# Will this change to a Trainium2 kernel pass its check?

The kernel runs 3 model parts in a row (fnetb, mingru, cerebras) on the 8 cores of one Trainium2 chip. It is written with Tile and Bass and kept as a source tree under src/, which a build step joins into one file. The check builds it, runs it in the instruction-level simulator with the race detector on, and compares the outputs with a reference. The source before the change passes.

## The change

~~~diff
--- a/src/common/banks.py
+++ b/src/common/banks.py
@@ -5,7 +5,7 @@
 COLUMNS = 0
 FLIP = (3, 2)
 MLP, FNETB_OUT, MLP_OUT = (0, 1, 2, 3), (6, 7), (4, 5)
-GATES, GATES_EARLY = (0, 1, 2, 3, 4, 5), (6, 7)
+GATES, GATES_EARLY = (0, 1, 2, 3, 4), (6, 7)
 OUT, OUT_FLIP = (4, 5), (2, 3)
 KEYS = (6, 7, 2, 3)
 CHAIN = (0, 1, 2, 3)
--- a/src/common/consts.py
+++ b/src/common/consts.py
@@ -38,7 +38,13 @@
             nc.vector.memset(table[:], 0.0)
         at = 0
         for name, n, length in columns:
-            nc.scalar.dma_start(out=self.coltab[at : at + n, 0:length], in_=ins[name].rearrange("(n f) -> n f", n=n))
+            if isinstance(n, tuple):
+                spans, n = n, len(n)
+                for i, (first, count) in enumerate(spans):
+                    spot = self.coltab[at + i : at + i + 1, 0:count]
+                    nc.scalar.dma_start(out=spot, in_=ins[name][first : first + count].unsqueeze(0))
+            else:
+                nc.scalar.dma_start(out=self.coltab[at : at + n, 0:length], in_=ins[name].rearrange("(n f) -> n f", n=n))
             self.where[name] = (at, n, length)
             at += n
         assert at <= 128
--- a/src/mingru/config.py
+++ b/src/mingru/config.py
@@ -1,10 +1,11 @@
 from src.common.layer import EIGHT
 D, CH, FF, EPS = 768, 192, 2048, 1e-6
-KD, KF, P, NB = D // 128, FF // 128, 96, 2
+KD, KF = D // 128, FF // 128
+BLOCKS = ((128, 64), (0, 128))
 CHUNKS = 2
 PER = KF // CHUNKS
 SHARDS = {"mingru_w_y": (None, EIGHT), "mingru_w_u": (None, EIGHT), "mingru_w_f": (None, EIGHT), "mingru_b_u": (EIGHT,), "mingru_b_f": (EIGHT,)}
-COLUMNS = [("mingru_b_u", 2, 96), ("mingru_b_f", 2, 96), ("mingru_g_m", 6, 128)]
+COLUMNS = [("mingru_b_u", BLOCKS, 128), ("mingru_b_f", BLOCKS, 128), ("mingru_g_m", 6, 128)]
 LANES = [("mingru_g_a", 6)]
 ROW_PARTS = [[("mingru_b_o", 0, D)]]
 
--- a/src/mingru/flow.py
+++ b/src/mingru/flow.py
@@ -2,9 +2,8 @@
 from src.common.norm import ACT
 from src.common.rows import EARLY
 from src.mingru import gates, mlp
-from src.mingru.config import NB
 def scan(env):
-    gates.bias(env)
+    gates.prepare(env)
     gates.gates(env)
     norm.table(env, ACT.Sqrt)
 def rest(env, between):
--- a/src/mingru/gates.py
+++ b/src/mingru/gates.py
@@ -2,26 +2,31 @@
 from src.common import banks, exchange, pe
 from src.common.pipeline import Pipeline
 from src.common.rows import blocks, places
-from src.mingru.config import KD, NB, P
+from src.mingru.config import BLOCKS, KD
 ALU = mybir.AluOpType
 ACT = mybir.ActivationFunctionType
-def bias(env):
-    env.nc.vector.tensor_scalar(env.arena["m.bf"][:], env.consts.col("mingru_b_f"), 1.5, 0.5, ALU.add, ALU.mult)
-    env.nc.vector.tensor_scalar(env.arena["m.bu"][:], env.consts.col("mingru_b_u"), -1.0, None, ALU.mult)
+def prepare(env):
+    a, nc = env.arena, env.nc
+    nc.vector.tensor_scalar(a["m.bf"][:], env.consts.col("mingru_b_f"), 1.5, 0.5, ALU.add, ALU.mult)
+    nc.vector.tensor_scalar(a["m.bu"][:], env.consts.col("mingru_b_u"), -1.0, None, ALU.mult)
+    first, n = BLOCKS[0]
+    for i, w in enumerate("fy"):
+        nc.vector.tensor_copy(a["m.wfy"][:, :, i, :], a[f"m.w{w}"][:, :, first : first + n])
 class Columns:
     def __init__(self, env, p, i, b, n, shape, before):
         a, slot = env.arena, i % 2
         self.env, self.p, self.i, self.b, self.n, self.shape = env, p, i, b, n, shape
         self.last, self.same = [*before, None, None][:2]
-        self.keep, self.side, self.trail = (a[f"m.{t}{slot}"][:, b, 0:n] for t in ("keep", "side", "trail"))
-        self.feed = a["m.feed"][:, b, 0:n]
+        self.p_ = slice(0, BLOCKS[b][1])
+        self.keep, self.side, self.trail = (a[f"m.{t}{slot}"][self.p_, b, 0:n] for t in ("keep", "side", "trail"))
+        self.feed = a["m.feed"][self.p_, b, 0:n]
     def run(self, who, ins, *marks):
         self.p.wait(who, *marks)
         return self.p.step(who, ins())
     def keep_gate(self, f, product):
-        act, half, b = self.env.nc.scalar.activation, self.env.consts.number[0.5][0:P], self.b
+        act, half, b = self.env.nc.scalar.activation, self.env.consts.number[0.5][self.p_], self.b
         gone = self.same and self.same.scanned
-        bias = self.env.arena["m.bf"][:, b : b + 1]
+        bias = self.env.arena["m.bf"][self.p_, b : b + 1]
         self.f_read = self.run("act", lambda: act(self.keep, f, ACT.Tanh, bias=bias, scale=0.5), product, gone)
         self.kept = self.run("act", lambda: act(self.keep, self.keep, ACT.Identity, bias=half, scale=0.5), self.f_read)
     def side_gate(self, y, product):
@@ -31,48 +36,58 @@
         v, a, b = self.env.nc.vector, self.env.arena, self.b
         feed = lambda: v.scalar_tensor_tensor(self.feed, self.keep, 1.0, u, ALU.subtract, ALU.mult)
         self.u_read = self.run("dve", feed, product, self.kept, self.last and self.last.scanned)
-        first = self.last.trail[:, self.last.n - 1 : self.last.n] if self.last else a["m.bu"][:, b : b + 1]
+        first = self.last.trail[:, self.last.n - 1 : self.last.n] if self.last else a["m.bu"][self.p_, b : b + 1]
         run = lambda: v.tensor_tensor_scan(self.trail, self.keep, self.feed, first, ALU.mult, ALU.subtract)
         self.scanned = self.run("dve", run, self.u_read, self.same and self.same.zed)
-        z, shape, bias = places(a[f"m.z{b}"])[self.i], self.shape, self.env.consts.col("mingru_b_u", b)
+        z, shape, bias = places(a[f"m.z{b}"])[self.i], self.shape, self.env.consts.col("mingru_b_u", b)[self.p_]
         both = lambda: v.scalar_tensor_tensor(z, shape(self.trail), bias, shape(self.side), ALU.add, ALU.mult)
         self.zed = self.run("dve", both, self.scanned, self.y_read)
-NAMES = ("hT", "wy", "wf", "wu", "bf", "bu", "feed", *(f"{t}{i}" for t in ("keep", "side", "trail") for i in range(2)))
-GROUPS = [(b, w) for b in range(NB) for w in ("wf", "wu", "wy")]
-NARROW = {("wf", 0): (0, 0), ("wy", 0): (0, 1), ("wf", 1): (0, 2), ("wy", 1): (0, 3), ("wu", 0): (1, 0), ("wu", 1): (1, 1)}
+NAMES = ("hT", "wy", "wf", "wu", "wfy", "bf", "bu", "feed", *(f"{t}{i}" for t in ("keep", "side", "trail") for i in range(2)))
+GROUPS = [(0, "fy"), (0, "u"), (1, "f"), (1, "u"), (1, "y")]
+NARROW = [(0, 0), (1, 1), (0, 1), (1, 0), (0, 2)]
 def gates(env):
     a = env.arena
-    wide = [a.bank(b, (P, 448)) for b in banks.GATES]
-    narrow = [a.bank(b, (P, 4, 128)) for b in banks.GATES_EARLY]
+    wide = [a.bank(b, (128, 448)) for b in banks.GATES]
+    narrow = [a.bank(b, (128, 4, 128)) for b in banks.GATES_EARLY]
     (n0, shape0, rhs0), (n1, shape1, rhs1), (_, _, rhs2) = blocks(a["m.hT"])
     with Pipeline(env, "gates", [*(a[f"m.{n}"] for n in NAMES), a["k.cols"], a["k.numbers"], *wide]) as p:
         def product(out, g, rhs, start=True):
-            b, w = GROUPS[g]
-            pairs = [(a[f"m.{w}"][:, k, b * P : (b + 1) * P], rhs(k)) for k in range(KD)]
-            return p.step("pe", pe.chain(env, out, pairs, start=start, skip_group_check=True))
-        spots = [NARROW[w, b] for b, w in GROUPS]
-        first = [narrow[i][:, j, :] for i, j in spots]
-        second = [bank[:] for bank in wide]
-        early = [product(shape0(first[g]), g, rhs0, start=spots[g][1] == 0) for g in range(6)]
-        marks = [product(shape1(second[g]), g, rhs1) for g in range(6)]
-        last = [max((m for m, s in zip(early, spots) if s[0] == i), key=lambda m: m.count) for i in range(2)]
-        before = consume(env, p, 0, (n0, shape0), first, [last[i] for i, _ in spots], [()] * NB)
+            (b, w), (first, n) = GROUPS[g], BLOCKS[GROUPS[g][0]]
+            both = w == "fy"
+            weights = lambda k: a["m.wfy"][:, k].rearrange("p i c -> p (i c)") if both else a[f"m.w{w}"][:, k, first : first + n]
+            pairs = [(weights(k), rhs(k)) for k in range(KD)]
+            return p.step("pe", pe.chain(env, out(slice(0, 128 if both else n)), pairs, start=start, skip_group_check=True))
+        spot = lambda g: (lambda rows: shape0(narrow[NARROW[g][0]][rows, NARROW[g][1], :]))
+        second = lambda g: (lambda rows: shape1(wide[g][rows, :]))
+        every = range(len(GROUPS))
+        order = sorted(every, key=lambda g: NARROW[g][1] > 0)
+        early = {g: product(spot(g), g, rhs0, start=NARROW[g][1] == 0) for g in order}
+        marks = [product(second(g), g, rhs1) for g in every]
+        last = [[early[g] for g in order if NARROW[g][0] == bank][-1] for bank in range(2)]
+        taken = [narrow[i][:, j, :] for i, j in NARROW]
+        before = consume(env, p, 0, (n0, shape0), taken, [last[i] for i, _ in NARROW], [()] * len(BLOCKS))
         for bank, mark in zip(narrow, (before[1][0].y_read, before[1][0].u_read)):
             p.release(bank, mark)
-        before = consume(env, p, 1, (n1, shape1), second, marks, before)
+        taken = [bank[:] for bank in wide]
+        before = consume(env, p, 1, (n1, shape1), taken, marks, before)
         marks = []
         for g, (b, w) in enumerate(GROUPS):
-            p.wait("pe", getattr(before[b][0], f"{w[1]}_read"))
-            marks.append(product(shape1(second[g]), g, rhs2))
-        before = consume(env, p, 2, (n1, shape1), second, marks, before)
-        for b in range(NB):
+            p.wait("pe", getattr(before[b][0], f"{w[-1]}_read"))
+            marks.append(product(second(g), g, rhs2))
+        before = consume(env, p, 2, (n1, shape1), taken, marks, before)
+        for b in range(len(BLOCKS)):
             p.transfer((a[f"m.zall{b}"][:], a[f"m.z{b}"][:]), before[b][0].zed, **exchange.SWAP)
 def consume(env, p, i, columns, inputs, products, before):
     now = []
-    for b in range(NB):
-        one, at = Columns(env, p, i, b, *columns, before[b]), {w: g for g, (c, w) in enumerate(GROUPS) if c == b}
-        for w, gate in (("wf", one.keep_gate), ("wy", one.side_gate), ("wu", one.scan)):
-            gate(inputs[at[w]], products[at[w]])
+    for b, (_, n) in enumerate(BLOCKS):
+        one = Columns(env, p, i, b, *columns, before[b])
+        at = {w: (inputs[g], products[g]) for g, (c, w) in enumerate(GROUPS) if c == b}
+        if "fy" in at:
+            both, product = at["fy"]
+            at.update(f=(both[0:n], product), y=(both[n : 2 * n], product))
+        one.keep_gate(at["f"][0][0:n], at["f"][1])
+        one.side_gate(at["y"][0][0:n], at["y"][1])
+        one.scan(at["u"][0][0:n], at["u"][1])
         now.append((one, *before[b]))
     return now
 
--- a/src/mingru/load.py
+++ b/src/mingru/load.py
@@ -1,8 +1,9 @@
-from src.mingru.config import CHUNKS, FF, P, PER
+from src.mingru.config import BLOCKS, CHUNKS, FF, PER
 def gates(env):
     return [[(env.arena[f"m.w{n}"][:], env.ins[f"mingru_w_{n}"].rearrange("(p k) c -> p k c", p=128))] for n in "yfu"]
 def out(env):
-    return [[(env.arena["m.wo"][:], env.ins["mingru_w_o"].rearrange("(c p) d -> p c d", p=P))]]
+    src = env.ins["mingru_w_o"].rearrange("(r c) d -> c r d", r=8)
+    return [[(env.arena[f"m.wo{b}"][:], src[first : first + n])] for b, (first, n) in enumerate(BLOCKS)]
 def mlp(env, c, parts):
     n, loads = FF // CHUNKS, []
     for w in parts:
--- a/src/mingru/mlp.py
+++ b/src/mingru/mlp.py
@@ -2,19 +2,19 @@
 from src.common import norm, pe
 from src.common.pipeline import Banks, Pipeline
 from src.common.rows import HALVES
-from src.mingru.config import CHUNKS, EPS, KD, NB, PER
+from src.mingru.config import BLOCKS, CHUNKS, EPS, KD, PER
 ALU = mybir.AluOpType
 ACT = mybir.ActivationFunctionType
 def project_out(env, banks, flip_banks):
-    a, nc, wo, x2, hn = env.arena, env.nc, *(env.arena[f"m.{n}"] for n in ("wo", "x2", "hn"))
+    a, nc, x2, hn = env.arena, env.nc, env.arena["m.x2"], env.arena["m.hn"]
     out = [a.bank(b, (128, 384)) for b in banks]
     for n, c in enumerate(HALVES):
         env.consts.add_row(out[n][:], "mingru_b_o", skip=n * 384, start=True)
         nc.tensor.matmul(out[n][:], env.consts.ident[:], a["f.y"][:, c], start=False, stop=False)
-    for b in range(NB):
+    for b in range(len(BLOCKS)):
         for n, c in enumerate(HALVES):
-            pairs = [(a[f"m.zall{b}"][:, r, :], wo[:, NB * r + b, c]) for r in range(8)]
-            pe.chain(env, out[n][:], pairs, start=False, stop=b == NB - 1)
+            pairs = [(a[f"m.zall{b}"][:, r, :], a[f"m.wo{b}"][:, r, c]) for r in range(8)]
+            pe.chain(env, out[n][:], pairs, start=False, stop=b == len(BLOCKS) - 1)
     env.warm(3)
     rstd = norm.rms_scale(env, "m.n1", [o[:] for o in out], [hn[:, c] for c in HALVES], EPS)
     for n, (c, on) in enumerate(zip(HALVES, ("dve", "act"))):
--- a/src/mingru/plan.py
+++ b/src/mingru/plan.py
@@ -1,20 +1,21 @@
 from src.common import norm
 from src.common.arena import BF16, F32, Buf
 from src.common.layer import Layer
-from src.mingru.config import CH, CHUNKS, COLUMNS, D, FF, KD, KF, LANES, NB, P, PER, ROW_PARTS, SHARDS
+from src.mingru.config import BLOCKS, CH, CHUNKS, COLUMNS, D, FF, KD, KF, LANES, PER, ROW_PARTS, SHARDS
 BUFS = [
     *[Buf(f"m.w{n}", (128, KD, CH), BF16) for n in "yfu"],
-    Buf("m.wo", (P, 16, D), BF16),
+    Buf("m.wfy", (128, KD, 2, 64), BF16),
+    *[Buf(f"m.wo{b}", (n, 8, D), BF16) for b, (_, n) in enumerate(BLOCKS)],
     *[Buf(f"m.w{n}{c}", (128, KD, FF // CHUNKS), BF16) for n in ("gate", "up") for c in range(CHUNKS)],
     *[Buf(f"m.wdown{c}", (128, PER, D), BF16) for c in range(CHUNKS)],
-    Buf("m.bf", (P, NB), F32),
-    Buf("m.bu", (P, NB), F32),
+    Buf("m.bf", (128, len(BLOCKS)), F32),
+    Buf("m.bu", (128, len(BLOCKS)), F32),
     Buf("m.hT", (128, 8, D), BF16, pinned="ahead"),
-    Buf("m.feed", (P, NB, 448), F32),
-    *[Buf(f"m.{t}{i}", (P, NB, 448), F32) for t in ("keep", "trail") for i in range(2)],
-    *[Buf(f"m.side{i}", (P, NB, 448), BF16) for i in range(2)],
-    *[Buf(f"m.z{b}", (P, 8, 128), BF16) for b in range(NB)],
-    *[Buf(f"m.zall{b}", (P, 8, 128), BF16, pinned="ahead") for b in range(NB)],
+    Buf("m.feed", (128, len(BLOCKS), 448), F32),
+    *[Buf(f"m.{t}{i}", (128, len(BLOCKS), 448), F32) for t in ("keep", "trail") for i in range(2)],
+    *[Buf(f"m.side{i}", (128, len(BLOCKS), 448), BF16) for i in range(2)],
+    *[Buf(f"m.z{b}", (n, 8, 128), BF16) for b, (_, n) in enumerate(BLOCKS)],
+    *[Buf(f"m.zall{b}", (n, 8, 128), BF16, pinned="ahead") for b, (_, n) in enumerate(BLOCKS)],
     Buf("m.x2", (128, D), F32),
     Buf("m.hn", (128, D), BF16),
     Buf("m.h2T", (128, KD, 128), BF16),
~~~

## Review

The diff rewrites src/mingru/gates.py most heavily: five products instead of six, and a joint "fy" product. This first look, taken from that hunk, is to find how the unchanged file orders products, reads, bank releases and the transfer at its end.

~~~text
$ cat -n src/mingru/gates.py | sed -n '1,80p'
1	from concourse import mybir
2	from src.common import banks, exchange, pe
3	from src.common.pipeline import Pipeline
4	from src.common.rows import blocks, places
5	from src.mingru.config import KD, NB, P
6	ALU = mybir.AluOpType
7	ACT = mybir.ActivationFunctionType
8	def bias(env):
9	    env.nc.vector.tensor_scalar(env.arena["m.bf"][:], env.consts.col("mingru_b_f"), 1.5, 0.5, ALU.add, ALU.mult)
10	    env.nc.vector.tensor_scalar(env.arena["m.bu"][:], env.consts.col("mingru_b_u"), -1.0, None, ALU.mult)
11	class Columns:
12	    def __init__(self, env, p, i, b, n, shape, before):
13	        a, slot = env.arena, i % 2
14	        self.env, self.p, self.i, self.b, self.n, self.shape = env, p, i, b, n, shape
15	        self.last, self.same = [*before, None, None][:2]
16	        self.keep, self.side, self.trail = (a[f"m.{t}{slot}"][:, b, 0:n] for t in ("keep", "side", "trail"))
17	        self.feed = a["m.feed"][:, b, 0:n]
18	    def run(self, who, ins, *marks):
19	        self.p.wait(who, *marks)
20	        return self.p.step(who, ins())
21	    def keep_gate(self, f, product):
22	        act, half, b = self.env.nc.scalar.activation, self.env.consts.number[0.5][0:P], self.b
23	        gone = self.same and self.same.scanned
24	        bias = self.env.arena["m.bf"][:, b : b + 1]
25	        self.f_read = self.run("act", lambda: act(self.keep, f, ACT.Tanh, bias=bias, scale=0.5), product, gone)
26	        self.kept = self.run("act", lambda: act(self.keep, self.keep, ACT.Identity, bias=half, scale=0.5), self.f_read)
27	    def side_gate(self, y, product):
28	        gone = self.same and self.same.zed
29	        self.y_read = self.run("act", lambda: self.env.nc.scalar.activation(self.side, y, ACT.Silu), product, gone)
30	    def scan(self, u, product):
31	        v, a, b = self.env.nc.vector, self.env.arena, self.b
32	        feed = lambda: v.scalar_tensor_tensor(self.feed, self.keep, 1.0, u, ALU.subtract, ALU.mult)
33	        self.u_read = self.run("dve", feed, product, self.kept, self.last and self.last.scanned)
34	        first = self.last.trail[:, self.last.n - 1 : self.last.n] if self.last else a["m.bu"][:, b : b + 1]
35	        run = lambda: v.tensor_tensor_scan(self.trail, self.keep, self.feed, first, ALU.mult, ALU.subtract)
36	        self.scanned = self.run("dve", run, self.u_read, self.same and self.same.zed)
37	        z, shape, bias = places(a[f"m.z{b}"])[self.i], self.shape, self.env.consts.col("mingru_b_u", b)
38	        both = lambda: v.scalar_tensor_tensor(z, shape(self.trail), bias, shape(self.side), ALU.add, ALU.mult)
39	        self.zed = self.run("dve", both, self.scanned, self.y_read)
40	NAMES = ("hT", "wy", "wf", "wu", "bf", "bu", "feed", *(f"{t}{i}" for t in ("keep", "side", "trail") for i in range(2)))
41	GROUPS = [(b, w) for b in range(NB) for w in ("wf", "wu", "wy")]
42	NARROW = {("wf", 0): (0, 0), ("wy", 0): (0, 1), ("wf", 1): (0, 2), ("wy", 1): (0, 3), ("wu", 0): (1, 0), ("wu", 1): (1, 1)}
43	def gates(env):
44	    a = env.arena
45	    wide = [a.bank(b, (P, 448)) for b in banks.GATES]
46	    narrow = [a.bank(b, (P, 4, 128)) for b in banks.GATES_EARLY]
47	    (n0, shape0, rhs0), (n1, shape1, rhs1), (_, _, rhs2) = blocks(a["m.hT"])
48	    with Pipeline(env, "gates", [*(a[f"m.{n}"] for n in NAMES), a["k.cols"], a["k.numbers"], *wide]) as p:
49	        def product(out, g, rhs, start=True):
50	            b, w = GROUPS[g]
51	            pairs = [(a[f"m.{w}"][:, k, b * P : (b + 1) * P], rhs(k)) for k in range(KD)]
52	            return p.step("pe", pe.chain(env, out, pairs, start=start, skip_group_check=True))
53	        spots = [NARROW[w, b] for b, w in GROUPS]
54	        first = [narrow[i][:, j, :] for i, j in spots]
55	        second = [bank[:] for bank in wide]
56	        early = [product(shape0(first[g]), g, rhs0, start=spots[g][1] == 0) for g in range(6)]
57	        marks = [product(shape1(second[g]), g, rhs1) for g in range(6)]
58	        last = [max((m for m, s in zip(early, spots) if s[0] == i), key=lambda m: m.count) for i in range(2)]
59	        before = consume(env, p, 0, (n0, shape0), first, [last[i] for i, _ in spots], [()] * NB)
60	        for bank, mark in zip(narrow, (before[1][0].y_read, before[1][0].u_read)):
61	            p.release(bank, mark)
62	        before = consume(env, p, 1, (n1, shape1), second, marks, before)
63	        marks = []
64	        for g, (b, w) in enumerate(GROUPS):
65	            p.wait("pe", getattr(before[b][0], f"{w[1]}_read"))
66	            marks.append(product(shape1(second[g]), g, rhs2))
67	        before = consume(env, p, 2, (n1, shape1), second, marks, before)
68	        for b in range(NB):
69	            p.transfer((a[f"m.zall{b}"][:], a[f"m.z{b}"][:]), before[b][0].zed, **exchange.SWAP)
70	def consume(env, p, i, columns, inputs, products, before):
71	    now = []
72	    for b in range(NB):
73	        one, at = Columns(env, p, i, b, *columns, before[b]), {w: g for g, (c, w) in enumerate(GROUPS) if c == b}
74	        for w, gate in (("wf", one.keep_gate), ("wy", one.side_gate), ("wu", one.scan)):
75	            gate(inputs[at[w]], products[at[w]])
76	        now.append((one, *before[b]))
77	    return now
~~~

The old file gives six products, early ones in listed order, and the last mark of each narrow bank taken by highest count; the new narrow order differs. Lines 48, 61 and 69 lean on Pipeline, imported at line 3. How do its wait, step, release and transfer order accesses and counts?

~~~text
$ cat -n src/common/pipeline.py | sed -n '1,80p'
1	from dataclasses import dataclass
2	from src.common import exchange
3	@dataclass(frozen=True)
4	class Mark:
5	    who: str
6	    count: int
7	class Pipeline:
8	    def __init__(self, env, name, tensors):
9	        self.env, self.name, self.tensors = env, name, tensors
10	        self.engines = {"pe": env.nc.tensor, "act": env.nc.scalar, "dve": env.nc.vector, "pool": env.nc.gpsimd}
11	        self.sems, self.counts, self.seen, self.done = env.pipeline_sems(), dict.fromkeys(self.engines, 0), {}, {}
12	        self.early, self.transfers = [], {}
13	    def __enter__(self):
14	        self.section = self.env.tc.tile_critical(name=self.name, done=self.done)
15	        self.section.__enter__()
16	        return self
17	    def __exit__(self, *error):
18	        if error[0] is None:
19	            whole = [t[:] for t in self.tensors]
20	            self.done.update({(self.sems[who], n): whole for who, n in self.counts.items() if n})
21	            self.done.update(self.transfers)
22	            for tensor, mark in self.early:
23	                key = (self.sems[mark.who], mark.count)
24	                self.done[key] = [*self.done.get(key, []), tensor[:]]
25	        return self.section.__exit__(*error)
26	    def release(self, tensor, mark):
27	        self.early.append((tensor, mark))
28	    def transfer(self, pair, *marks, **pattern):
29	        self.wait("pool", *marks)
30	        self.transfers.update(exchange.start(self.env, *pair, **pattern))
31	    def step(self, who, ins):
32	        ins.then_inc(self.sems[who], 1)
33	        self.counts[who] += 1
34	        return Mark(who, self.counts[who])
35	    def wait(self, who, *marks):
36	        for mark in marks:
37	            if mark is not None and self.seen.get((who, mark.who), 0) < mark.count:
38	                self.engines[who].wait_ge(self.sems[mark.who], mark.count)
39	                self.seen[who, mark.who] = mark.count
40	class Banks:
41	    def __init__(self, pipeline, tiles):
42	        self.pipeline, self.tiles, self.readers, self.turn = pipeline, tiles, [()] * len(tiles), 0
43	    def take(self):
44	        slot = self.turn % len(self.tiles)
45	        self.turn += 1
46	        self.pipeline.wait("pe", *self.readers[slot])
47	        return slot, self.tiles[slot]
48	    def read_by(self, slot, *marks):
49	        self.readers[slot] = marks
~~~

In Pipeline, wait skips marks already seen and done ties the listed tensors to final counts, so mark order matters. The product of the diff passes an output sliced by rows to pe.chain, called at line 52. How does chain set start and shapes?

~~~text
$ cat -n src/common/pe.py | sed -n '1,50p'
1	from concourse import mybir
2	from src.common.arena import BF16, Ring
3	ACT = mybir.ActivationFunctionType
4	ALU = mybir.AluOpType
5	def chain(env, out, pairs, start=True, stop=True, **kw):
6	    pairs = list(pairs)
7	    for i, (lhsT, rhs) in enumerate(pairs):
8	        last = env.nc.tensor.matmul(out, lhsT, rhs, start=start and i == 0, stop=stop and i == len(pairs) - 1, **kw)
9	    return last
10	def flip(env, ring, blocks, rows=128):
11	    n = blocks[0].free_size()
12	    bank = ring.take((128, len(blocks), rows), BF16)
13	    for i, b in enumerate(blocks):
14	        env.nc.tensor.transpose(bank[0:n, i, :], b, env.consts.ident[0:rows, 0:rows])
15	    return bank
16	def scaled(env, out, in_, scale, bias=None, on="act"):
17	    nc = env.nc
18	    if on == "act":
19	        return nc.scalar.activation(out, in_, ACT.Identity, bias=0.0 if bias is None else bias, scale=scale)
20	    if bias is None:
21	        return nc.vector.tensor_scalar_mul(out, in_, scale)
22	    return nc.vector.tensor_scalar(out, in_, scale, bias, ALU.mult, ALU.add)
23	def flip_scaled(env, banks, x, out, gain, bias=None, lanes=False):
24	    col, rows, n = env.consts.col, x.shape[0], x.free_size() // 128
25	    split = n - n // (2 if bias else 3)
26	    blocks = [x[:, k::n] if lanes else x[:, k * 128 : (k + 1) * 128] for k in range(n)]
27	    parts = zip(banks, (blocks[:split], blocks[split:]))
28	    first, second = [flip(env, Ring(env.arena, (bank,)), some, rows) for bank, some in parts]
29	    if bias:
30	        for k in range(split):
31	            scaled(env, out[:, k, :], first[:, k, :], col(gain, k), col(bias, k), "dve")
32	    else:
33	        gains = col(gain)[:, 0:split].unsqueeze(2).to_broadcast([128, split, rows])
34	        env.nc.vector.tensor_mul(out[:, 0:split, :], first[:], gains)
35	    for k in range(split, n):
36	        scaled(env, out[:, k, :], second[:, k - split, :], col(gain, k), col(bias, k) if bias else None)
37	def keep_warm(env, bank, us):
38	    n = int(us * 0.7 / 0.22)
39	    if n > 0:
40	        out, ident = env.arena.bank(bank, (128, 4, 128)), env.consts.ident
41	        for _ in range(n):
42	            env.nc.tensor.matmul(out[:], ident[:], ident[:].unsqueeze(1).to_broadcast([128, 4, 128]), start=True, stop=True)
~~~

The file gates.py imports blocks and places from src/common/rows.py at line 4. The diff slices z through places and calls shape0 or shape1 on row slices of the banks. Do these helpers fix a partition count or an axis order that 64 or 128 rows could break?

~~~text
$ cat -n src/common/rows.py | sed -n '1,40p'
1	from concourse import bass
2	LATE, EARLY = slice(0, 112), slice(112, 128)
3	HALVES = (slice(0, 384), slice(384, 768))
4	def own(pid):
5	    span = (lambda first, n: slice(first, first + n)) if isinstance(pid, int) else bass.ds
6	    return ((LATE, span(pid * 112 + 128, 112)), (EARLY, span(pid * 16, 16)))
7	def blocks(hT):
8	    view = hT[:].rearrange("p r (k t) -> p k r t", t=128)
9	    return [
10	        (128, lambda ap: ap.rearrange("p (r t) -> p r t", r=8), lambda k: view[:, k, :, EARLY]),
11	        (448, lambda ap: ap.rearrange("p (r t) -> p r t", r=4), lambda k: view[:, k, 0:4, LATE]),
12	        (448, lambda ap: ap.rearrange("p (r t) -> p r t", r=4), lambda k: view[:, k, 4:8, LATE]),
13	    ]
14	def places(z):
15	    return [z[:, :, EARLY], z[:, 0:4, LATE], z[:, 4:8, LATE]]
~~~

The hunk in src/common/consts.py adds row spans to the column table while block 0 fills 64 of its 128 entries. This look is to show whether the table is cleared first, how it is transposed, and which users unpack the column tuples.

~~~text
$ cat -n src/common/consts.py | sed -n '1,80p'
1	from concourse import bass, mybir
2	from concourse.masks import make_identity
3	from src.common.arena import BF16, F32, Buf
4	ALU = mybir.AluOpType
5	def bufs(rows, lanes):
6	    return [
7	        Buf("k.ident", (128, 128), BF16),
8	        Buf("k.half", (128, 64), BF16),
9	        Buf("k.own", (128, 16), BF16),
10	        Buf("k.fold", (128, 16), BF16),
11	        Buf("k.numbers", (128, 4), F32),
12	        Buf("k.spare", (1, 1), F32),
13	        Buf("k.mark", (1, 1), BF16),
14	        Buf("k.lane", (128, 4), F32),
15	        Buf("k.coltab", (128, 128), BF16),
16	        *[Buf(f"k.lanes{i}", (128, lanes), dtype) for i, dtype in enumerate((BF16, F32))],
17	        Buf("k.cols", (128, 128), F32),
18	        *[Buf(f"k.rows{i}", (n, 768), BF16) for i, n in enumerate(rows)],
19	        *[Buf(f"k.pick{i}", (n, n, 128), BF16) for i, n in enumerate(rows)],
20	    ]
21	class Consts:
22	    def __init__(self, env, columns, lanes, rows):
23	        self.env, arena = env, env.arena
24	        self.ident, self.half, self.own, self.fold = (arena[f"k.{n}"] for n in ("ident", "half", "own", "fold"))
25	        self.coltab, self.cols = arena["k.coltab"], arena["k.cols"]
26	        self.rows, self.pick = ([arena[f"k.{n}{i}"] for i in range(len(rows))] for n in ("rows", "pick"))
27	        self.number = {x: arena["k.numbers"][:, i : i + 1] for i, x in enumerate((0.5, 0.25, 1e-6, 1e-5))}
28	        self.lane = arena["k.lane"]
29	        self.where, self.row_of = {}, {}
30	        make_identity(env.nc, self.ident[:])
31	        self.lanes = [arena[f"k.lanes{i}"] for i in range(2)]
32	        self.load(columns, lanes, rows)
33	        self.matrices()
34	    def load(self, columns, lanes, rows):
35	        nc, ins = self.env.nc, self.env.ins
36	        nc.vector.memset(self.coltab[:], 0.0)
37	        for table in self.rows:
38	            nc.vector.memset(table[:], 0.0)
39	        at = 0
40	        for name, n, length in columns:
41	            nc.scalar.dma_start(out=self.coltab[at : at + n, 0:length], in_=ins[name].rearrange("(n f) -> n f", n=n))
42	            self.where[name] = (at, n, length)
43	            at += n
44	        assert at <= 128
45	        at = 0
46	        for name, n in lanes:
47	            nc.scalar.dma_start(out=self.lanes[0][:, at : at + n], in_=ins[name].rearrange("(p k) -> p k", p=128))
48	            self.where[name] = (at, n)
49	            at += n
50	        for i, layer in enumerate(rows):
51	            for r, parts in enumerate(layer):
52	                c = 0
53	                for name, first, length in parts:
54	                    nc.gpsimd.dma_start(out=self.rows[i][r : r + 1, c : c + length], in_=ins[name][first : first + length].unsqueeze(0))
55	                    self.row_of[name, first] = (i, r, c)
56	                    c += length
57	    def matrices(self):
58	        nc, ident = self.env.nc, self.ident
59	        for x, col in self.number.items():
60	            nc.vector.memset(col, x)
61	        for pick in self.pick:
62	            nc.gpsimd.memset(pick[:], 0.0)
63	            nc.gpsimd.affine_select(
64	                out=pick[:], in_=pick[:], compare_op=ALU.not_equal, fill=1.0, base=0,
65	                pattern=[[-1, pick.shape[1]], [0, 128]], channel_multiplier=1,
66	            )
67	        pid = self.env.index(nc.vector)
68	        nc.vector.tensor_copy(self.half[:], ident[:, bass.ds(pid % 2 * 64, 64)])
69	        own = ident[:].rearrange("p (h s i) -> p h s i", h=2, s=8)[:, :, bass.ds(pid, 1), :]
70	        nc.vector.tensor_copy(self.own[:].rearrange("p (h s i) -> p h s i", h=2, s=1), own)
71	        for w in range(4):
72	            nc.vector.reduce_sum(self.lane[:, w : w + 1], ident[:, w::4], axis=mybir.AxisListType.X)
73	        nc.vector.tensor_copy(self.fold[:], ident[:, 0:16])
74	        for r in range(1, 8):
75	            nc.vector.tensor_add(self.fold[:], self.fold[:], ident[:, 16 * r : 16 * r + 16])
76	    def flip_columns(self, bank):
77	        self.env.nc.tensor.transpose(bank[:], self.coltab[:], self.ident[:])
78	        self.env.nc.vector.tensor_copy(self.cols[:], bank[:])
79	        self.env.nc.vector.tensor_copy(self.lanes[1][:], self.lanes[0][:])
80	    def keep(self):
~~~

pe.py lines 5-9 start a bank on the first matmul when start is set; rows.py slices keep the partition axis free, and consts.py line 36 clears the whole table, so the half row is defined. Lines 81 on are unseen: how do col and the other users read the tuples in where?

~~~text
$ cat -n src/common/consts.py | sed -n '76,125p'
76	    def flip_columns(self, bank):
77	        self.env.nc.tensor.transpose(bank[:], self.coltab[:], self.ident[:])
78	        self.env.nc.vector.tensor_copy(self.cols[:], bank[:])
79	        self.env.nc.vector.tensor_copy(self.lanes[1][:], self.lanes[0][:])
80	    def keep(self):
81	        for b in bufs([table.shape[0] for table in self.rows], self.lanes[0].shape[1]):
82	            self.env.arena.touch(b.name)
83	    def col(self, name, i=None):
84	        at, n, *length = self.where[name]
85	        if not length:
86	            return self.lanes[1][:, at : at + n] if i is None else self.lanes[1][:, at + i : at + i + 1]
87	        [length] = length
88	        return self.cols[0:length, at : at + n] if i is None else self.cols[0:length, at + i : at + i + 1]
89	    def add_row(self, out, name, first=0, skip=0, start=False, stop=False):
90	        m, n = out.shape[0], out.free_size()
91	        i, r, c = self.row_of[name, first]
92	        return self.env.nc.tensor.matmul(out, self.pick[i][:, r, 0:m], self.rows[i][:, c + skip : c + skip + n], start=start, stop=stop)
~~~

Narrow banks 6 and 7 are also FNETB_OUT in the banks.py hunk, and early release marks from gates.py line 61 guard their next use. This look takes the arena, to find how tiles and banks are placed, in which order, and until when.

~~~text
$ cat -n src/common/arena.py | sed -n '1,80p'
1	from dataclasses import dataclass
2	from random import Random
3	from concourse import mybir
4	BF16 = mybir.dt.bfloat16
5	F32 = mybir.dt.float32
6	LIMIT = 212800
7	BANK = 2048
8	RESTS = (400, 250, 150, 100, 60, 30, 10, 0)
9	@dataclass(frozen=True)
10	class Buf:
11	    name: str
12	    shape: tuple
13	    dtype: object
14	    pinned: str = ""
15	def row_bytes(buf):
16	    n = 4 if buf.dtype is F32 else 2
17	    for d in buf.shape[1:]:
18	        n *= d
19	    return (n + 31) // 32 * 32
20	def first_fit(bufs, spans):
21	    placed, offsets = [], {}
22	    for b in bufs:
23	        (lo, hi), n, spot = spans[b.name], row_bytes(b), 0
24	        for start, end, first, last in sorted(placed):
25	            if first <= hi and lo <= last and start < spot + n and spot < end:
26	                spot = end
27	        placed.append((spot, spot + n, lo, hi))
28	        offsets[b.name] = spot
29	    return max(end for _, end, _, _ in placed), offsets
30	def pack(bufs, spans):
31	    dice, best = Random(1), None
32	    for rest in RESTS:
33	        long = {name: (first, last + rest) for name, (first, last) in spans.items()}
34	        weight = {b.name: row_bytes(b) * (spans[b.name][1] - spans[b.name][0] + 1) for b in bufs}
35	        for turn in range(60):
36	            order = sorted(bufs, key=lambda b: -weight[b.name] * (1 if turn == 0 else dice.uniform(0.3, 1)))
37	            top, offsets = first_fit(order, long)
38	            best = min(best or top, top)
39	            if top <= LIMIT:
40	                return offsets
41	    raise AssertionError(f"the plan needs {best} bytes, {LIMIT} are there")
42	class Arena:
43	    def __init__(self, nc, psum, base, plan, spans):
44	        self.nc, self.psum, self.base, self.plan = nc, psum, base, plan
45	        self.offsets = pack([plan[name] for name in spans], spans)
46	        self.made, self.count = {}, 0
47	    def __getitem__(self, name):
48	        if name not in self.made:
49	            b = self.plan[name]
50	            self.made[name] = self.nc.alloc_sbuf_tensor_at(name.replace(".", "_"), list(b.shape), b.dtype, offset=self.base + self.offsets[name])
51	        return self.made[name]
52	    def touch(self, name):
53	        assert name in self.made, name
54	    def sent(self, dst, src):
55	        pass
56	    def bank(self, i, shape, dtype=F32):
57	        self.count += 1
58	        return self.psum.tile(list(shape), dtype, name=f"bank{i}_{self.count}", offset=i * BANK)
59	class Ring:
60	    def __init__(self, arena, banks):
61	        self.arena, self.banks, self.turn = arena, tuple(banks), 0
62	    def take(self, shape, dtype=F32):
63	        self.turn += 1
64	        return self.arena.bank(self.banks[(self.turn - 1) % len(self.banks)], shape, dtype)
~~~

The diff renames gates.bias, retires NB, P and m.wo, and drops bank 5 from banks.GATES. Which lines in src/ use these names, call the gates and load functions, or set bank groups, and in what order do they run?

~~~text
$ grep -rnE '\bNB\b|mingru|m\.(wo|wf|wy|wfy|zall|hT|z\{)|gates\.|banks\.|FNETB_OUT|GATES' src
src/main.py:10:from src.mingru.plan import LAYER as MINGRU
src/main.py:14:def tile_stack_fnetb_mingru_cerebras_kernel(tc, ins, outs):
src/NAME:1:stack_fnetb_mingru_cerebras
src/schedule.py:8:from src.mingru import flow as mingru, load as m_load
src/schedule.py:20:    env.fill = fill = Fill(lambda us: pe.keep_warm(env, banks.WARM, us))
src/schedule.py:21:    ring = Ring(a, banks.KEYS)
src/schedule.py:40:    mingru.scan(env)
src/schedule.py:51:    mingru.rest(env, between)
src/common/banks.py:7:MLP, FNETB_OUT, MLP_OUT = (0, 1, 2, 3), (6, 7), (4, 5)
src/common/banks.py:8:GATES, GATES_EARLY = (0, 1, 2, 3, 4, 5), (6, 7)
src/fnetb/flow.py:7:    mix.tables(env, banks.MIX_TABLES)
src/fnetb/flow.py:8:    mix.first_product(env, banks.MIX_FIRST)
src/fnetb/flow.py:9:    env.consts.flip_columns(a.bank(banks.COLUMNS, (128, 128), env.consts.coltab.dtype))
src/fnetb/flow.py:10:    y = mix.second_product(env, banks.MIX_SECOND)
src/fnetb/flow.py:11:    mix.row_params(env, banks.MIX_ROWS)
src/fnetb/flow.py:12:    norms.first(env, y, banks.FLIP)
src/fnetb/flow.py:14:    y = mlp.mlp(env, banks.MLP, banks.FNETB_OUT)
src/fnetb/flow.py:17:    norms.second(env, y, banks.FLIP)
src/fnetb/flow.py:21:    exchange.send(env, env.arena["m.hT"][:], hT, **exchange.GATHER)
src/fnetb/norms.py:23:    pe.flip_scaled(env, banks, hn[:], a["f.hT"], "mingru_g_a", lanes=True)
src/mingru/gates.py:5:from src.mingru.config import KD, NB, P
src/mingru/gates.py:9:    env.nc.vector.tensor_scalar(env.arena["m.bf"][:], env.consts.col("mingru_b_f"), 1.5, 0.5, ALU.add, ALU.mult)
src/mingru/gates.py:10:    env.nc.vector.tensor_scalar(env.arena["m.bu"][:], env.consts.col("mingru_b_u"), -1.0, None, ALU.mult)
src/mingru/gates.py:37:        z, shape, bias = places(a[f"m.z{b}"])[self.i], self.shape, self.env.consts.col("mingru_b_u", b)
src/mingru/gates.py:41:GROUPS = [(b, w) for b in range(NB) for w in ("wf", "wu", "wy")]
src/mingru/gates.py:45:    wide = [a.bank(b, (P, 448)) for b in banks.GATES]
src/mingru/gates.py:46:    narrow = [a.bank(b, (P, 4, 128)) for b in banks.GATES_EARLY]
src/mingru/gates.py:47:    (n0, shape0, rhs0), (n1, shape1, rhs1), (_, _, rhs2) = blocks(a["m.hT"])
src/mingru/gates.py:59:        before = consume(env, p, 0, (n0, shape0), first, [last[i] for i, _ in spots], [()] * NB)
src/mingru/gates.py:68:        for b in range(NB):
src/mingru/gates.py:69:            p.transfer((a[f"m.zall{b}"][:], a[f"m.z{b}"][:]), before[b][0].zed, **exchange.SWAP)
src/mingru/gates.py:72:    for b in range(NB):
src/mingru/config.py:3:KD, KF, P, NB = D // 128, FF // 128, 96, 2
src/mingru/config.py:6:SHARDS = {"mingru_w_y": (None, EIGHT), "mingru_w_u": (None, EIGHT), "mingru_w_f": (None, EIGHT), "mingru_b_u": (EIGHT,), "mingru_b_f": (EIGHT,)}
src/mingru/config.py:7:COLUMNS = [("mingru_b_u", 2, 96), ("mingru_b_f", 2, 96), ("mingru_g_m", 6, 128)]
src/mingru/config.py:8:LANES = [("mingru_g_a", 6)]
src/mingru/config.py:9:ROW_PARTS = [[("mingru_b_o", 0, D)]]
src/mingru/flow.py:4:from src.mingru import gates, mlp
src/mingru/flow.py:5:from src.mingru.config import NB
src/mingru/flow.py:7:    gates.bias(env)
(101 lines in all)
~~~

banks.py is shared, consts.py line 88 cuts the rows to length, and arena.py packs by spans with a 212800 limit. The grep showed scan and rest at schedule.py lines 40 and 51, and m_load imported at line 8. When are m.wf and m.wy loaded relative to the copies in prepare?

~~~text
$ cat -n src/schedule.py | sed -n '1,75p'
1	from src.cerebras import attend, flow as cerebras, keys, load as c_load
2	from src.common import banks, norm, pe
3	from src.common.arena import Ring
4	from src.common.fill import Fill
5	from src.common.norm import ACT
6	from src.common.stream import SMALL
7	from src.fnetb import flow as fnetb, load as f_load
8	from src.mingru import flow as mingru, load as m_load
9	from src.outputs import Rows
10	def begin(env):
11	    env.stream.flow(4)
12	    env.stream.run(f_load.inputs(env))
13	    env.stream.flow()
14	    f_load.own_rows(env)
15	def run(env):
16	    with env.tc.manual_schedule():
17	        stages(env)
18	def stages(env):
19	    a, stream = env.arena, env.stream
20	    env.fill = fill = Fill(lambda us: pe.keep_warm(env, banks.WARM, us))
21	    ring = Ring(a, banks.KEYS)
22	    stream.run(f_load.weights(env))
23	    stream.flow(8, SMALL)
24	    stream.run(m_load.gates(env))
25	    env.warm(8)
26	    stream.run(m_load.out(env))
27	    fnetb.run(env)
28	    fnetb.hand_over(env)
29	    env.warm(11)
30	    stream.flow(8)
31	    stream.run(m_load.mlp(env, 0, ("gate",)) + c_load.keys(env, 0) + c_load.keys(env, 1))
32	    stream.flow(6, SMALL)
33	    stream.run(m_load.mlp(env, 0, ("up",)))
34	    stream.flow(8, SMALL)
35	    stream.run(m_load.mlp(env, 1, ("gate", "up")))
36	    stream.flow(8)
37	    stream.run(m_load.mlp(env, 0, ("down",)) + m_load.mlp(env, 1, ("down",)))
38	    for h in range(3):
39	        fill.add(keys.flip(env, h, ring))
40	    mingru.scan(env)
41	    outputs = [Rows(env, 0, "f.y"), Rows(env, 1, "m.y")]
42	    outputs[0].collect()
43	    fill(11.5)
44	    env.warm(1)
45	    def between():
46	        stream.seen(a["m.h2T"][:])
47	        attend.clear_mask(env)
48	        stream.run(c_load.keys(env, 2))
49	        stream.flow(6, SMALL)
50	        stream.run(c_load.qkv(env))
51	    mingru.rest(env, between)
52	    norm.table(env, ACT.Sqrt)
53	    fill(12)
54	    env.warm(3)
55	    cerebras.chain(env, outputs)
56	    for name in ("f.y", "m.y"):
57	        a.touch(name)
~~~

The diff makes zall0 and z0 64 rows and zall1 and z1 128 rows; gates.py line 69 sends them by exchange.SWAP. Does src/common/exchange.py accept such partition counts, and which semaphores does each transfer take?

~~~text
$ cat -n src/common/exchange.py | sed -n '1,80p'
1	from concourse.replica_groups import get_cc_xor_peer_info
2	from src.common.rows import own as own_rows
3	def semaphores(env):
4	    env.sends += 1
5	    return [env.tc.alloc_semaphore(f"{kind}_{env.sends}", fresh=True) for kind in ("landed", "left")]
6	def settle(env, src):
7	    env.nc.gpsimd.memset(src[0:1, 0:1], 0.0)
8	def start(env, dst, src, **pattern):
9	    pool, (landed, left) = env.nc.gpsimd, semaphores(env)
10	    pool.remote_dma_broadcast_einops(dst, src, remote_sem=landed, local_sem=left, **pattern)
11	    env.arena.sent(dst, src)
12	    return {(landed, 16): [dst.tensor.ap()], (left, pool.remote_dma_broadcast_local_sem_inc): [src.tensor.ap()]}
13	def send(env, dst, src, **pattern):
14	    done = {}
15	    with env.tc.tile_critical(name=f"send{env.sends}", done=done):
16	        done.update(start(env, dst, src, **pattern))
17	def to_first(env, rows, own):
18	    pool, total, (landed, left) = env.nc.gpsimd, 256, semaphores(env)
19	    with env.tc.tile_critical(name=f"send{env.sends}", done={(landed, total): [rows[:, :]], (left, total): [own[:]]}):
20	        for arm in pool.switch_core_id(n=128):
21	            rank, home = arm.logical % 8, arm.logical - arm.logical % 8
22	            peers = {r: get_cc_xor_peer_info(home + r, r) for r in range(1, 8)}
23	            engines = {r: bin(peer.peer_dma_mask).count("1") for r, peer in peers.items()}
24	            if rank:
25	                peer = peers[rank]
26	                for here, there in own_rows(rank):
27	                    pool.remote_dma(
28	                        rows[there, :], own[here, :], remote_sem=landed, local_sem=left,
29	                        pid=peer.peer_pid, routing_id=peer.peer_routing_id, dma_engine_mask=peer.peer_dma_mask,
30	                    )
31	            pool.sem_inc(landed, total if rank else total - 2 * sum(engines.values()))
32	            pool.sem_inc(left, total - 2 * engines[rank] if rank else total)
33	def gather_rows(env, dst, src, halves=1):
34	    send(env, dst, src, repeat="R (h i) f -> S (h R i) f", sizes={"h": halves})
35	def swap_rows(env, dst, src, halves=1):
36	    send(env, dst, src, rearrange="R (h S i) f -> S (R h i) f", sizes={"h": halves})
37	GATHER = dict(repeat="R p f -> S p R f")
38	SWAP = dict(rearrange="R p S f -> S p R f")
~~~

The grep result showed fnetb/flow.py line 14 hand banks.FNETB_OUT, banks 6 and 7, to mlp.mlp; gates takes the same two as narrow banks. How does src/fnetb/mlp.py write those banks, and does it share a bank between groups with start flags?

~~~text
$ cat -n src/fnetb/mlp.py | sed -n '1,50p'
1	from concourse import mybir
2	from src.common import pe
3	from src.common.pipeline import Banks, Pipeline
4	from src.common.rows import HALVES
5	from src.fnetb.config import CHUNKS, DOWN, KD, KF, PER
6	ACT = mybir.ActivationFunctionType
7	def mlp(env, ring, banks):
8	    a = env.arena
9	    out = [a.bank(b, (128, 384)) for b in banks]
10	    for n, c in enumerate(HALVES):
11	        env.consts.add_row(out[n][:], "fnetb_b_m0down", skip=n * 384, start=True)
12	    for c in range(CHUNKS):
13	        chunk(env, c, [a.bank(b, (128, 128)) for b in ring], out)
14	    return [o[:] for o in out]
15	def chunk(env, c, tiles, out):
16	    a, nc = env.arena, env.nc
17	    up, hidT, cols = (a[n] for n in (f"f.wup{c}", "f.hidT", "k.cols"))
18	    parts = [(a[f"f.wdown{i}"], first, end) for i, (first, end) in enumerate(DOWN) if c * PER <= first < (c + 1) * PER]
19	    xT, ident = a["f.xT"], env.consts.ident
20	    with Pipeline(env, f"f_mlp{c}", [up, *(w for w, _, _ in parts), xT, hidT, cols, *[ident] * (c == 0), *tiles, *out]) as p:
21	        ring, marks = Banks(p, tiles), []
22	        for i in range(PER):
23	            f, (slot, bank) = c * PER + i, ring.take()
24	            product = p.step("pe", pe.chain(env, bank[:], [(up[:, k, i * 128 : (i + 1) * 128], xT[:, k, :]) for k in range(KD)]))
25	            p.wait("act", product)
26	            bias = env.consts.col("fnetb_b_m0up", f)
27	            marks.append(p.step("act", nc.scalar.activation(hidT[:, f, :], bank[:], ACT.Gelu_apprx_tanh, bias=bias)))
28	            ring.read_by(slot, marks[-1])
29	        for k in range(KD if c == 0 else 0):
30	            spot = out[2 * k // KD][:, k % (KD // 2) * 128 : (k % (KD // 2) + 1) * 128]
31	            nc.tensor.matmul(spot, xT[:, k, :], ident[:], start=False, stop=False)
32	        for f, down, first in [(f, w, first) for w, first, end in parts for f in range(first, end)]:
33	            p.wait("pe", marks[f - c * PER])
34	            for n, half in enumerate(HALVES):
35	                last = nc.tensor.matmul(out[n][:], hidT[:, f, :], down[:, f - first, half], start=False, stop=f == KF - 1)
36	        p.step("pe", last)
~~~

schedule.py loads at 24 and 26 precede scan at 40, exchange.py fixes no partition count, and mlp.py starts each output bank with a bias row of 384 columns. Open: does anything else still use NB, how are pinned buffers placed, and how does src/common/stream.py split the w_o loads?

~~~text
$ grep -rnE '\bNB\b|pinned|m\.wo|"wo"|WARM =|\.shape\[|for .* in (loads|parts|groups|pieces|group|pairs|steps)|def (run|flow|seen|piece|split|cut|sent|load)|SMALL =|ahead|sync\.dma_start|remote_dma_broadcast' src
src/outputs.py:15:                self.env.nc.sync.dma_start(out=self.out[rest, :], in_=self.rows[rest, :])
src/schedule.py:15:def run(env):
src/common/norm.py:15:    nc, rows = env.nc, parts[0].shape[0]
src/common/norm.py:24:    nc, s, rows, scale = env.nc, env.arena[f"{name}.s"], parts[0].shape[0], 1.0 / sum(x.free_size() for x in parts)
src/common/arena.py:14:    pinned: str = ""
src/common/arena.py:17:    for d in buf.shape[1:]:
src/common/arena.py:54:    def sent(self, dst, src):
src/common/rehearse.py:30:        return math.prod(self.shape[1:])
src/common/rehearse.py:36:        return self.view([*self.shape[:axis], 1, *self.shape[axis:]])
src/common/rehearse.py:65:            pinned = self.plan[name].pinned
src/common/rehearse.py:66:            self.span[name] = 0 if pinned else first, FOREVER if pinned == "always" else self.tick
src/common/rehearse.py:69:    def sent(self, dst, src):
src/common/banks.py:14:WARM = 1
src/common/stream.py:1:DEPTH, PIECE, SMALL = 12, 600 << 10, 300 << 10
src/common/stream.py:6:    def flow(self, depth=DEPTH, piece=PIECE):
src/common/stream.py:12:    def sent(self):
src/common/stream.py:14:    def seen(self, arriving):
src/common/stream.py:17:    def run(self, loads):
src/common/stream.py:18:        for pairs in loads:
src/common/stream.py:19:            self.load([piece for dst, src in pairs for piece in self.pieces(dst, src)])
src/common/stream.py:20:    def load(self, pieces):
src/common/stream.py:23:            for dst, src in pieces:
src/common/stream.py:30:                nc.sync.dma_start(out=dst, in_=src).then_inc(self.ring[slot], 16)
src/common/stream.py:35:        self.wait(self.env.nc.sync.dma_start(out=out, in_=in_).ins)
src/common/stream.py:40:    def pieces(self, dst, src):
src/common/consts.py:34:    def load(self, columns, lanes, rows):
src/common/consts.py:53:                for name, first, length in parts:
src/common/consts.py:65:                pattern=[[-1, pick.shape[1]], [0, 128]], channel_multiplier=1,
src/common/consts.py:81:        for b in bufs([table.shape[0] for table in self.rows], self.lanes[0].shape[1]):
src/common/consts.py:90:        m, n = out.shape[0], out.free_size()
src/common/wide.py:7:    pe.chain(env, bank, [(bT[:, k, :], w[:, k, cols]) for k in range(bT.shape[1])], start=False, stop=False)
src/common/wide.py:9:    pe.chain(env, bank, [(xT[:, k, :], w[:, k, cols]) for k in range(xT.shape[1])], start=False)
src/common/exchange.py:10:    pool.remote_dma_broadcast_einops(dst, src, remote_sem=landed, local_sem=left, **pattern)
src/common/exchange.py:12:    return {(landed, 16): [dst.tensor.ap()], (left, pool.remote_dma_broadcast_local_sem_inc): [src.tensor.ap()]}
src/common/pe.py:24:    col, rows, n = env.consts.col, x.shape[0], x.free_size() // 128
src/common/pe.py:28:    first, second = [flip(env, Ring(env.arena, (bank,)), some, rows) for bank, some in parts]
src/fnetb/flow.py:4:def run(env):
src/fnetb/mlp.py:20:    with Pipeline(env, f"f_mlp{c}", [up, *(w for w, _, _ in parts), xT, hidT, cols, *[ident] * (c == 0), *tiles, *out]) as p:
src/fnetb/mlp.py:32:        for f, down, first in [(f, w, first) for w, first, end in parts for f in range(first, end)]:
src/mingru/gates.py:5:from src.mingru.config import KD, NB, P
(106 lines in all)
~~~

The grep gave stream.py 17-19, which runs every pair through pieces, and rehearse.py 65-66, which spans pinned buffers from 0; it did not show how pieces cuts w_o, and its list is cut at 40 lines of 106, so further use of NB stays open. Open too: whether the packer fits wfy, whose row is 6*2*64*2 = 1536 bytes. Does the changed kernel pass the check?

## Verdict

1. The change cuts 192 channels into 64 and 128 rows, merges the f and y products of block 0, and drops bank 5 from the wide banks.
2. Start flags, the weightiest risk: pe.py 8 starts a bank on its first matmul when start is set. The new order is groups 0, 3, 1, 2, 4, so both 128-row starts, at slot 0 of banks 6 and 7, precede the other slots. It closes.
3. Waits: the last PE marks are 5 for bank 6 and 3 for bank 7. The releases at gates.py 60-61 name the last act read of bank 6 (f and y) and the last dve read of bank 7 (u). For the third pass "fy" waits for y_read, which follows f_read on act. It closes.
4. wfy: schedule.py 24 loads before scan at 40; wfy is added to the Pipeline names. Tile likely orders the copies before PE.
5. Columns: consts.py 36 clears the table, so the half-filled row is defined; where still holds a number for n, and cols[0:128] fits. It closes.
6. Output: row r*192+c of w_o pairs with channel c of core r in both blocks; exchange.py 38 keeps p free. Values agree; the piece split of stream.py stays open, likely harmless.
7. Memory: wfy adds 1536 bytes per partition, wo keeps 24576 in two halves. The packer result under 212800 is open, likely a fit. Remaining uses of NB are open, likely none. The ACT read of rows 64-127 written to rows 0-63 is likely legal.

Forecast: passes.

## The check

~~~text
tile_stack_fnetb_mingru_cerebras.py: 38 modules, 1440 lines
Relative error of output 0 in the simulator: 3.515e-03
Relative error of output 1 in the simulator: 5.828e-03
Relative error of output 2 in the simulator: 7.009e-03
1 passed
~~~

## What the pass rests on

The check passed: errors 3.515e-03, 5.828e-03 and 7.009e-03, which does not show why. The safety likely rests on the sorted order in gates, which starts bank 7 before its second slot accumulates. Which lines of lib/ describe what start does to a PSUM bank?

~~~text
$ grep -rnE 'skip_group_check|zero.?region|has_written|pending.?zero|accumulat.*(flag|start)|start=(True|False).*(bank|PSUM|clear|accum)' lib/concourse
(library or docs, not printed)
~~~

Which lines of the pages of docs/ say what a matmul with start set clears, by bank or by bytes, and what one without start does to stale bytes?

~~~text
$ grep -rnE 'skip_group_check|zero.?region|has_written|pending.?zero|start=(True|False)|start flag|accumulate flag' docs
(library or docs, not printed)
~~~

From the diff's sorted line in src/mingru/gates.py: does the line that sets order occur once there, and next to which lines do the early products and last marks stand?

~~~text
$ grep -rnE 'order|early|NARROW|start=' src/mingru/gates.py
47:NARROW = [(0, 0), (1, 1), (0, 1), (1, 0), (0, 2)]
54:        def product(out, g, rhs, start=True):
59:            return p.step("pe", pe.chain(env, out(slice(0, 128 if both else n)), pairs, start=start, skip_group_check=True))
60:        spot = lambda g: (lambda rows: shape0(narrow[NARROW[g][0]][rows, NARROW[g][1], :]))
63:        order = sorted(every, key=lambda g: NARROW[g][1] > 0)
64:        early = {g: product(spot(g), g, rhs0, start=NARROW[g][1] == 0) for g in order}
66:        last = [[early[g] for g in order if NARROW[g][0] == bank][-1] for bank in range(2)]
67:        taken = [narrow[i][:, j, :] for i, j in NARROW]
68:        before = consume(env, p, 0, (n0, shape0), taken, [last[i] for i, _ in NARROW], [()] * len(BLOCKS))
~~~

gates.py line 63 holds order once, and docs 02-psum.md lines 13, 168 and 170 bear on the bits a bank keeps and on an add onto another tensor's bytes. Does the check at line 170 still hold when the group check is skipped?

~~~text
$ cat -n docs/trainium-docs/memories/02-psum.md | sed -n '164,174p'
(library or docs, not printed)
~~~

With group 1 ahead of group 3, the outcome depends on what last set bits in bank 7. fnetb/mlp.py line 35 writes 384 columns of FNETB_OUT banks. Which other groups in banks.py use bank 7?

~~~text
$ cat -n src/common/banks.py | sed -n '1,20p'
1	MIX_TABLES = (6, 7)
2	MIX_FIRST = (0, 1, 2, 3, 4, 5)
3	MIX_SECOND = (6, 7)
4	MIX_ROWS = (1, 2)
5	COLUMNS = 0
6	FLIP = (3, 2)
7	MLP, FNETB_OUT, MLP_OUT = (0, 1, 2, 3), (6, 7), (4, 5)
8	GATES, GATES_EARLY = (0, 1, 2, 3, 4), (6, 7)
9	OUT, OUT_FLIP = (4, 5), (2, 3)
10	KEYS = (6, 7, 2, 3)
11	CHAIN = (0, 1, 2, 3)
12	QKV, QKV_FLIP, UP_FLIP, UP = (1, 2, 3), (0, 4, 5), (2, 3, 6), (4, 5)
13	SCORES, WEIGHTS, MIXES = (4, 5, 0), (6, 7), (1, 2, 3)
14	WARM = 1
~~~

banks.py line 7 gives banks 6 and 7 to FNETB_OUT, and 02-psum.md says that skipping the group check does not switch off the conflict check at line 170; key flips use bank 7 too, unplaced here. Without the sorted order, does group 1 read bytes of another tensor?

The sorted order in src/mingru/gates.py line 63 guards the has_written bits of bank 7. Group 3 at slot 0 starts the bank and clears them before group 1 writes slot 1 without start. In plain order group 1 comes first, where the 384-column matmuls of src/fnetb/mlp.py line 35 left bits set over columns 128-255. Its first matmul then adds onto bytes of the fnetb output tile, which the simulator should refuse. Counts, waits and the last mark of each bank stay correct.

~~~diff
--- a/src/mingru/gates.py
+++ b/src/mingru/gates.py
@@ -60,7 +60,7 @@
         spot = lambda g: (lambda rows: shape0(narrow[NARROW[g][0]][rows, NARROW[g][1], :]))
         second = lambda g: (lambda rows: shape1(wide[g][rows, :]))
         every = range(len(GROUPS))
-        order = sorted(every, key=lambda g: NARROW[g][1] > 0)
+        order = list(every)
         early = {g: product(spot(g), g, rhs0, start=NARROW[g][1] == 0) for g in order}
         marks = [product(second(g), g, rhs1) for g in every]
         last = [[early[g] for g in order if NARROW[g][0] == bank][-1] for bank in range(2)]
~~~

Likely a bad read: the build should succeed, then the simulator should stop at a matmul of group 1 in the early products with "potentially conflicting with", naming an earlier tile of bank 7, likely the fnetb output tile.

~~~text
tile_stack_fnetb_mingru_cerebras.py: 38 modules, 1440 lines
E   concourse.bass_interp.WorkerFailure: Worker process crashed during simulation: 1 (exit code 1), 4 (exit code 1)
E   Worker 1 raised RuntimeError: Attempt to read data for psum tensor bank7_45_1321 (id: 45) accessed memory that's potentially conflicting with
E     - bank7_22_725 (debug: Some(OpDebugInfo(OpDebugInfoData { op_name: None, tensorizer_id: None, filename: Some("tile_stack_fnetb_mingru_cerebras.py"), lineno: Some(95), bass_funcname: Some("common_arena__Arena.bank"), kernel_name: Some("test_tile_stack_fnetb_mingru_cerebras:timed_kernel"), 
E    [len(self.mem_ids) = 116]
E   caused by RuntimeError: in instruction I-1337: OpDebugInfo(OpDebugInfoData { op_name: None, tensorizer_id: None, filename: Some("tile_stack_fnetb_mingru_cerebras.py"), lineno: Some(769), bass_funcname: Some("common_pe__chain"), kernel_name: Some("test_tile_stack_fnetb_mingru_cerebras:timed_kernel"), 
E   (The other workers' errors are in this exception's `raised`, and on stderr.)
1 failed
~~~

## Why

In src/mingru/gates.py the sorted order issues group 3, the 128-row product with start at slot 0 of bank 7, before group 1, which writes slot 1 without start. By docs/trainium-docs/memories/02-psum.md, start clears the written bits of the bank in the quadrants it touches, and the simulator raises if a matmul without start would add, where the bit is set, onto bytes last written by another tensor. With plain order, worker 1 raised "potentially conflicting with" in pe.chain, between bank7_45_1321 and the earlier bank7_22_725. The message does not name that tile's writer; waits, release marks and wfy were not tested apart. Among the early gate products in bank 7, the one with start came first in both passing versions, and the run failed where one without start came ahead.

Read before the verdict: src/mingru/gates.py:1-80, src/common/pipeline.py:1-80, src/common/pe.py:1-50, src/common/rows.py:1-40, src/common/consts.py:1-80, src/common/consts.py:76-125, src/common/arena.py:1-80, src/schedule.py:1-75, src/common/exchange.py:1-80, src/fnetb/mlp.py:1-50.
